# Will this change to a Trainium2 kernel pass its check?

The kernel runs 4 model parts in a row (deberta, vae, musicgen, opt350) on the 8 cores of one Trainium2 chip. It is written with Tile and Bass and kept as a source tree under src/, which a build step joins into one file. The check builds it, runs it in the instruction-level simulator with the race detector on, and compares the outputs with a reference. The source before the change passes.

## The change

~~~diff
--- a/src/common/stream.py
+++ b/src/common/stream.py
@@ -10,6 +10,7 @@
                 self.engine.dma_start(out=out, in_=in_).then_inc(sem, 16)
     def hold(self, tensor):
         self.engine.keepalive_nop([self.engine.lower_ap(tensor)])
-    def rows(self, tensor, source):
-        self.load(tensor, (tensor[:], source.rearrange("(a p) c -> p a c", p=128)))
+    def rows(self, tensor, source, first=0):
+        blocks = source.shape[0] // 128
+        self.load(tensor, (tensor[:, first:first + blocks, :], source.rearrange("(a p) c -> p a c", p=128)))
 
--- a/src/deberta/layer.py
+++ b/src/deberta/layer.py
@@ -4,9 +4,11 @@
     qkv.project(k, d)
     qkv.pick_own(k, d)
     mix_and_swap(k, d)
-def feed_forward(k, d):
+def feed_forward(k, d, load_tokens, load_up):
     out.project_out(k, d)
+    load_tokens()
     ffn.expand(k, d)
+    load_up()
     ffn.contract(k, d)
 def mix_and_swap(k, d):
     outs = [(d.gotA[:], d.mixA[:]), (d.gotB[64:128], d.mixB[64:128])]
--- a/src/musicgen/layer.py
+++ b/src/musicgen/layer.py
@@ -3,9 +3,12 @@
 def load(k, m, *names):
     for n in names:
         if n == "mem":
-            k.stream.load(m.mem, (m.mem[:], k.ins["musicgen_mem"][:, :]))
+            k.gentle.load(m.mem, (m.mem[:], k.ins["musicgen_mem"][:, :]))
         else:
-            k.stream.rows(m.w[n], k.ins["musicgen_w_" + n][:, :])
+            source, blocks = k.ins["musicgen_w_" + n], m.w[n].shape[1]
+            step = {"o": 2, "co": 2, "up": 4, "down": 2}.get(n, blocks)
+            for a in range(0, blocks, step):
+                k.gentle.rows(m.w[n], source[128 * a:128 * (a + step), :], a)
 def run(k, m, source, xT, homes, beside):
     with Exchange(k, [m.got[0][:], m.got[1][:], m.got_tail[:], m.got_rows[:], *(h[0] for h in homes)], 4 + len(homes)) as x:
         attention.to_itself(k, m, source)
--- a/src/schedule.py
+++ b/src/schedule.py
@@ -33,6 +33,7 @@
         self.consts = Consts(self.nc, self.arena, 0)
         self.sections = Sections(tc, self.nc)
         self.stream = Stream(tc, self.nc.sync, "stream", 12)
+        self.gentle = Stream(tc, self.nc.sync, "gentle", 2)
         self.start = Stream(tc, self.nc.scalar, "start", 2)
         self.side = Stream(tc, self.nc.gpsimd, "side", 4)
     def read_index(self):
@@ -42,6 +43,8 @@
 def params(k, stream, layer, prefix, names, slot):
     vectors = [(n, k.ins[prefix + n] if n != "time" else k.ins[prefix + n][0, :]) for n in names]
     return Params(k, layer, vectors, PARAMS + 512 * slot, stream)
+def between(k, m, o):
+    musicgen.load(k, m, "down")
 def beside_vae(k, d, e, m, o):
     def first():
         k.consts.cast()
@@ -49,20 +52,15 @@
             p.turn(7)
         turn_back.run(k, d)
         k.stream.hold(e.norms[0].got[:])
-        musicgen.load(k, m, "ck", "cv", "mem", "q", "k", "v")
+        opt350.load(k, o, "k_past")
     def second():
         embed.keys_of_memory(k, m)
         k.stream.hold(e.norms[1].got[:])
-        musicgen.load(k, m, "o", "cq")
+        opt350.load(k, o, "v_past")
     def third():
         k.stream.hold(e.got_x[:])
-        musicgen.load(k, m, "co", "up", "down")
-        opt350.load(k, o, "k_past")
+        opt350.load(k, o, "q", "k", "v", "o", "up")
     return first, second, third
-def beside_musicgen(k, m, o, i):
-    opt_attention.turn_keys(k, o, i)
-    k.stream.hold(m.got[i][:])
-    opt350.load(k, o, *(("q", "k", "v", "o", "up"), ("down",))[i])
 def last_stores(k, m, e, only):
     vae_output.store_output(k, e, only)
     musicgen_output.store(k, m)
@@ -89,17 +87,18 @@
         k.stream.hold(d.gotA[:])
         k.stream.hold(d.gotB[64:128])
         vae.load(k, e, "c1", "c2", *"kvqo")
+        musicgen.load(k, m, "ck", "cv", "q", "k", "v", "o", "cq")
         k.dp.turn(7)
         edges.load(k, e)
-        deberta.feed_forward(k, d)
+        deberta.feed_forward(k, d, lambda: musicgen.load(k, m, "mem", "co", "up"), lambda: between(k, m, o))
         vae.run(k, e, d.y0T, beside_vae(k, d, e, m, o))
         k.stream.hold(e.rows[:])
-        opt350.load(k, o, "v_past")
+        opt350.load(k, o, "down")
         opt_attention.clear(k, o)
         only = dict(cond=nc.sync.partition_id() == 0)
         opt_attention.turn_keys(k, o, 2)
         homes = [vae_output.home(e), deberta.home(d)]
-        musicgen.run(k, m, e.rows, o.xT, homes, lambda i: beside_musicgen(k, m, o, i))
+        musicgen.run(k, m, e.rows, o.xT, homes, lambda i: opt_attention.turn_keys(k, o, i))
         k.stream.hold(m.got_rows[:])
         deberta.store_output(k, d, only)
         ride = m.y2[:], m.y2_mine[:], "R p c -> S (R p) c"
~~~

## Review

The diff adds a second stream named gentle on nc.sync with the count 2 and moves musicgen loads ahead of deberta.feed_forward in src/schedule.py. This read starts from those hunks: where in src/schedule.py are the streams and plans made?

~~~text
$ cat -n src/schedule.py | sed -n '1,80p'
1	from contextlib import ExitStack
2	from src.common import tables
3	from src.common.arena import Arena
4	from src.common.consts import Consts
5	from src.common.map import PARAMS
6	from src.common.params import Params
7	from src.common.section import Sections
8	from src.common.stream import Stream
9	from src.common.warm import keep_warm
10	from src.deberta import layer as deberta
11	from src.deberta import load as deberta_load
12	from src.deberta import turn_back
13	from src.deberta.config import VECTORS as DEBERTA_VECTORS
14	from src.deberta.plan import Plan as DebertaPlan
15	from src.musicgen import embed
16	from src.musicgen import layer as musicgen
17	from src.musicgen import output as musicgen_output
18	from src.musicgen.config import VECTORS as MUSICGEN_VECTORS
19	from src.musicgen.plan import Plan as MusicgenPlan
20	from src.opt350 import attention as opt_attention
21	from src.opt350 import layer as opt350
22	from src.opt350.config import VECTORS as OPT_VECTORS
23	from src.opt350.plan import Plan as OptPlan
24	from src.vae import edges
25	from src.vae import layer as vae
26	from src.vae import output as vae_output
27	from src.vae.config import VECTORS as VAE_VECTORS
28	from src.vae.plan import Plan as VaePlan
29	class Kernel:
30	    def __init__(self, tc, ins, outs, stack):
31	        self.tc, self.nc, self.ins, self.outs = tc, tc.nc, ins, outs
32	        self.arena = Arena(tc, stack)
33	        self.consts = Consts(self.nc, self.arena, 0)
34	        self.sections = Sections(tc, self.nc)
35	        self.stream = Stream(tc, self.nc.sync, "stream", 12)
36	        self.start = Stream(tc, self.nc.scalar, "start", 2)
37	        self.side = Stream(tc, self.nc.gpsimd, "side", 4)
38	    def read_index(self):
39	        self.parity_v = self.nc.vector.partition_id() % 2
40	        self.rank_g = self.nc.gpsimd.partition_id()
41	        self.parity_g = self.rank_g % 2
42	def params(k, stream, layer, prefix, names, slot):
43	    vectors = [(n, k.ins[prefix + n] if n != "time" else k.ins[prefix + n][0, :]) for n in names]
44	    return Params(k, layer, vectors, PARAMS + 512 * slot, stream)
45	def beside_vae(k, d, e, m, o):
46	    def first():
47	        k.consts.cast()
48	        for p in (k.vp, k.mp, k.op):
49	            p.turn(7)
50	        turn_back.run(k, d)
51	        k.stream.hold(e.norms[0].got[:])
52	        musicgen.load(k, m, "ck", "cv", "mem", "q", "k", "v")
53	    def second():
54	        embed.keys_of_memory(k, m)
55	        k.stream.hold(e.norms[1].got[:])
56	        musicgen.load(k, m, "o", "cq")
57	    def third():
58	        k.stream.hold(e.got_x[:])
59	        musicgen.load(k, m, "co", "up", "down")
60	        opt350.load(k, o, "k_past")
61	    return first, second, third
62	def beside_musicgen(k, m, o, i):
63	    opt_attention.turn_keys(k, o, i)
64	    k.stream.hold(m.got[i][:])
65	    opt350.load(k, o, *(("q", "k", "v", "o", "up"), ("down",))[i])
66	def last_stores(k, m, e, only):
67	    vae_output.store_output(k, e, only)
68	    musicgen_output.store(k, m)
69	def run(tc, ins, outs):
70	    with ExitStack() as stack:
71	        stack.enter_context(tc.manual_schedule())
72	        k = Kernel(tc, ins, outs, stack)
73	        nc = k.nc
74	        d, e, m, o = DebertaPlan(k.arena), VaePlan(k.arena), MusicgenPlan(k.arena), OptPlan(k.arena)
75	        k.read_index()
76	        k.consts.load_eye(k.start)
77	        deberta_load.first(k, d)
78	        keep_warm(k, 4, 8, k.consts.ones)
79	        tables.load(k, tables.LN_EXP)
80	        nc.gpsimd.keepalive_nop([nc.gpsimd.lower_ap(d.x[6][:])])
~~~

The lines showed the streams at 35-37 and the plans at 74, and the printed lines stop at 80, so the order of holds around vae.load is not shown yet. The diff also changes Stream in src/common/stream.py. This read follows Stream: how does load count on its numbered semaphores, and what does hold do on the engine?

~~~text
$ cat -n src/common/stream.py | sed -n '1,40p'
1	class Stream:
2	    def __init__(self, tc, engine, name, depth):
3	        self.tc, self.engine, self.name, self.turn = tc, engine, name, 0
4	        self.ring = [tc.alloc_semaphore(f"{name}_{i}") for i in range(depth)]
5	    def load(self, tensor, *pieces):
6	        sem = self.ring[self.turn % len(self.ring)]
7	        self.turn += 1
8	        with self.tc.tile_critical(name=f"{self.name}_{self.turn}", done={(sem, 16 * len(pieces)): [tensor[:]]}):
9	            for out, in_ in pieces:
10	                self.engine.dma_start(out=out, in_=in_).then_inc(sem, 16)
11	    def hold(self, tensor):
12	        self.engine.keepalive_nop([self.engine.lower_ap(tensor)])
13	    def rows(self, tensor, source):
14	        self.load(tensor, (tensor[:], source.rearrange("(a p) c -> p a c", p=128)))
~~~

The diff also inserts musicgen.load between vae.load and deberta.feed_forward in src/schedule.py, past line 80 where the printed lines ended. This read takes the rest of that function: which holds and loads stand ahead of the moved loads, and what follows them up to the stores?

~~~text
$ cat -n src/schedule.py | sed -n '80,125p'
80	        nc.gpsimd.keepalive_nop([nc.gpsimd.lower_ap(d.x[6][:])])
81	        deberta_load.second(k, d)
82	        deberta_load.third(k, d)
83	        k.dp = params(k, k.side, "d", "deberta_", DEBERTA_VECTORS, 0)
84	        k.consts.load_rest(k.stream)
85	        k.vp = params(k, k.stream, "v", "vae_", VAE_VECTORS, 1)
86	        k.mp = params(k, k.stream, "m", "musicgen_", MUSICGEN_VECTORS, 2)
87	        k.op = params(k, k.stream, "o", "opt350_", OPT_VECTORS, 3)
88	        deberta.project_and_mix(k, d)
89	        k.stream.hold(d.gotA[:])
90	        k.stream.hold(d.gotB[64:128])
91	        vae.load(k, e, "c1", "c2", *"kvqo")
92	        k.dp.turn(7)
93	        edges.load(k, e)
94	        deberta.feed_forward(k, d)
95	        vae.run(k, e, d.y0T, beside_vae(k, d, e, m, o))
96	        k.stream.hold(e.rows[:])
97	        opt350.load(k, o, "v_past")
98	        opt_attention.clear(k, o)
99	        only = dict(cond=nc.sync.partition_id() == 0)
100	        opt_attention.turn_keys(k, o, 2)
101	        homes = [vae_output.home(e), deberta.home(d)]
102	        musicgen.run(k, m, e.rows, o.xT, homes, lambda i: beside_musicgen(k, m, o, i))
103	        k.stream.hold(m.got_rows[:])
104	        deberta.store_output(k, d, only)
105	        ride = m.y2[:], m.y2_mine[:], "R p c -> S (R p) c"
106	        opt350.run(k, o, lambda: musicgen_output.fold_rows(k, m), ride, lambda: last_stores(k, m, e, only))
~~~

Those lines showed vae.load at 91 behind the holds of d.gotA and d.gotB at 89-90; by the diff, the first of the moved loads follow at once with no hold of their own. Hazards: shared bytes with live deberta or vae tiles, partial writes of one tensor, reuse of two gentle semaphores, and a blocked sync queue. PARAMS at line 5 comes from src/common/map.py: which byte regions are set there?

~~~text
$ cat -n src/common/map.py | sed -n '1,40p'
1	PARAMS = 5_376
2	EDGES = 7_424
3	VAE_WEIGHTS = 7_936
4	MUSICGEN_WORK = VAE_WEIGHTS
5	OPT_WORK = 33_408
6	DEBERTA_UP = VAE_WEIGHTS + 40_960
7	OPT_WEIGHTS = DEBERTA_UP
8	MUSICGEN_DOWN = OPT_WEIGHTS + 16_384
9	DEBERTA_DOWN = DEBERTA_UP + 36_864
10	VAE_WORK = DEBERTA_DOWN
11	DEBERTA_TOKENS = DEBERTA_DOWN + 36_864
12	OPT_DOWN = DEBERTA_TOKENS
13	OPT_TURNED = DEBERTA_TOKENS + 8_192
14	HOME_1 = DEBERTA_TOKENS + 18_432
15	DEBERTA_HEADS = DEBERTA_TOKENS + 30_720
16	MUSICGEN_WEIGHTS = DEBERTA_HEADS
~~~

The map showed MUSICGEN_WEIGHTS equal to DEBERTA_HEADS, and MUSICGEN_DOWN lying 16,384 above DEBERTA_UP, so the moved weights lie on deberta's bytes. The names of the deberta and musicgen plans stand in lines 14 and 19 of src/schedule.py. Where does the musicgen plan place each weight loaded before and inside feed_forward?

~~~text
$ cat -n src/musicgen/plan.py | sed -n '1,60p'
1	from src.common.arena import BF, F32
2	from src.common.map import MUSICGEN_DOWN, MUSICGEN_WEIGHTS, MUSICGEN_WORK
3	from src.musicgen.config import DIM, HB, HID, KB, MB, MEM, T, TAIL
4	class Plan:
5	    def __init__(self, arena):
6	        at, o = arena.place, MUSICGEN_WEIGHTS
7	        self.w = {n: at(f"m_w_{n}", [128, KB, 128], BF, o + 2_048 * i) for i, n in enumerate(("q", "k", "v", "cq"))}
8	        o += 8_192
9	        self.w |= {n: at(f"m_w_{n}", [128, MB, 128], BF, o + 1_536 * i) for i, n in enumerate(("ck", "cv"))}
10	        o += 3_072
11	        self.w |= {n: at(f"m_w_{n}", [128, KB, DIM], BF, o + 16_384 * i) for i, n in enumerate(("o", "co"))}
12	        o += 32_768
13	        self.w["up"] = at("m_w_up", [128, KB, HID], BF, o)
14	        self.mem = at("m_mem", [128, MEM], BF, o + 8_192)
15	        self.memT = at("m_memT", [128, MB, T], BF, o + 9_728)
16	        self.ckT = at("m_ckT", [128, T], BF, o + 11_264)
17	        self.cv = at("m_cv", [128, 128], BF, o + 11_520)
18	        self.w["down"] = at("m_w_down", [128, HB, DIM], BF, MUSICGEN_DOWN)
19	        o = MUSICGEN_WORK
20	        self.x = at("m_x", [T, DIM], F32, o)
21	        self.xn = at("m_xn", [T, DIM], BF, o + 4_096)
22	        self.hT = at("m_hT", [128, KB, T], BF, o + 6_144)
23	        o += 8_192
24	        self.qT = at("m_qT", [128, T], BF, o)
25	        self.kT = at("m_kT", [128, T], BF, o + 256)
26	        self.v = at("m_v", [128, 128], BF, o + 512)
27	        self.s = at("m_s", [T, 2, T], F32, o + 768)
28	        self.p = at("m_p", [T, 2, T], BF, o + 1_792)
29	        self.pT = at("m_pT", [T, 2, T], BF, o + 2_304)
30	        self.mix = [at(f"m_mix{i}", [128, T], BF, o + 2_816 + 256 * i) for i in range(2)]
31	        self.got = [at(f"m_got{i}", [128, 8, T], BF, o + 3_328 + 2_048 * i) for i in range(2)]
32	        self.small = at("m_small", [128, 24], F32, o + 7_424)
33	        self.soft = at("m_soft", [128, 4, 2], F32, o + 7_520)
34	        o += 7_552
35	        self.hid = at("m_hid", [128, HB, T], BF, o)
36	        self.part = at("m_part", [T, DIM], BF, o + 1_024)
37	        self.tail = at("m_tail", [128, KB, TAIL], BF, o + 3_072)
38	        self.got_tail = at("m_got_tail", [128, 8, KB * TAIL], BF, o + 3_456)
39	        self.xT_tail = at("m_xT_tail", [128, KB, TAIL], F32, o + 6_528)
40	        o += 7_296
41	        self.got_rows = at("m_got_rows", [128, DIM], BF, o)
42	        self.y2_mine = at("m_y2_mine", [16, DIM], BF, MUSICGEN_WORK + 6_144)
43	        self.y2 = at("m_y2", [128, DIM], BF, MUSICGEN_WORK + 4_096)
~~~

The musicgen plan showed q, k, v, cq, ck, cv, o, co, up and mem stacked from MUSICGEN_WEIGHTS and down alone at MUSICGEN_DOWN. The map puts DEBERTA_HEADS at that first base and DEBERTA_UP and DEBERTA_DOWN around the second. DebertaPlan is imported in line 14 of src/schedule.py: which deberta tiles, live in feed_forward, lie on those bytes?

~~~text
$ cat -n src/deberta/plan.py | sed -n '1,60p'
1	from src.common.arena import BF, F32
2	from src.common.map import DEBERTA_DOWN, DEBERTA_TOKENS, DEBERTA_UP, VAE_WORK
3	from src.deberta.config import HALF, HB, KB, MINE, QUERIES, TOKENS, WINDOW
4	class Plan:
5	    def __init__(self, arena):
6	        at = arena.place
7	        self.w_up = [at(f"d_w_up{i}", [128, KB, 768], BF, DEBERTA_UP + 9_216 * i) for i in range(4)]
8	        self.w_down = [at(f"d_w_down{i}", [128, 6, KB * 128], BF, DEBERTA_DOWN + 9_216 * i) for i in range(4)]
9	        o = DEBERTA_TOKENS
10	        self.xT = at("d_xT", [128, KB, TOKENS], BF, o)
11	        self.x = [at(f"d_x{i}", [128, KB * 128], BF, o + 15_360 + 1_536 * i) for i in range(10)]
12	        self.s = [at(f"d_s{i}", [128, TOKENS], F32, o + 15_360 + 5_120 * i) for i in range(2)]
13	        self.p = [at(f"d_p{i}", [128, TOKENS], BF, o + 25_600 + 2_560 * i) for i in range(2)]
14	        o += 30_720
15	        self.w_qkv = [at(f"d_w_{n}", [128, KB, 192], BF, o + 2_304 * i) for i, n in enumerate("qkv")]
16	        o += 6_912
17	        self.kT = [at(f"d_kT{i}", [128, TOKENS], BF, o + 2_560 * i) for i in range(2)]
18	        o += 5_120
19	        self.qT = [at(f"d_qT{i}", [128, QUERIES], BF, o + 1_280 * i) for i in range(2)]
20	        self.v = at("d_v", [128, TOKENS // 128, 192], BF, o + 2_560)
21	        self.mix = at("d_mix", [128, 5, 192], BF, o + 6_400)
22	        o += 8_320
23	        self.win = [at(f"d_win{h}", [128, WINDOW], BF, o + 4_608 * h) for h in range(3)]
24	        o += 13_824
25	        self.pT = [at(f"d_pT{i}", [128, 10, 128], BF, o + 2_560 * i) for i in range(2)]
26	        self.xqT = at("d_xqT", [128, KB, QUERIES], BF, o)
27	        o += 7_680
28	        self.mixA = at("d_mixA", [128, 8, HALF], BF, o)
29	        self.mixB = at("d_mixB", [128, 8, HALF], BF, o + 1_280)
30	        self.gotA = at("d_gotA", [128, 8, HALF], BF, o + 2_560)
31	        self.gotB = at("d_gotB", [128, 8, HALF], BF, o + 3_840)
32	        o += 5_120
33	        self.small = at("d_small", [128, 15, 4], F32, o)
34	        self.b_rows = at("d_b_rows", [3, 192], BF, o + 256)
35	        self.b = at("d_b", [128, 6], F32, o + 640)
36	        o += 672
37	        self.w_oA = at("d_w_oA", [128, 4, KB * 128], BF, o)
38	        self.w_oB = at("d_w_oB", [128, 2, KB * 128], BF, o + 6_144)
39	        o += 9_216
40	        self.xoT = at("d_xoT", [128, KB, MINE], BF, o)
41	        self.end = o + 1_920
42	        o = DEBERTA_TOKENS
43	        self.z = at("d_z", [128, KB, MINE], F32, o)
44	        self.work = at("d_work", [128, KB, MINE], F32, o + 3_840)
45	        self.x1 = at("d_x1", [128, KB, MINE], F32, o + 7_680)
46	        self.x1b = [at(f"d_x1b{b}", [128, MINE], BF, o + 13_440 + 320 * b) for b in range(KB)]
47	        o += 15_360
48	        self.sq = at("d_sq", [128, KB, MINE], BF, o + 10_240)
49	        self.zb = at("d_zb", [128, KB, MINE], BF, o + 12_160)
50	        self.hid = at("d_hid", [128, HB, MINE], BF, o)
51	        self.stat = at("d_stat", [128, MINE], F32, DEBERTA_TOKENS + 11_520)
52	        self.y0T = at("d_y0T", [128, 4, MINE], BF, o + 8_320)
53	        self.y0T_rest = at("d_y0T_rest", [128, KB - 4, MINE], BF, o + 9_600)
54	        self.y0 = at("d_y0", [HALF, 2, KB * 128], BF, o)
55	        self.home = at("d_home", [HALF, 8, 2, KB * 128], BF, VAE_WORK)
~~~

The deberta plan showed w_qkv, kT, qT, v, mix and win under the first musicgen batch, mixA to w_oA under co, up and mem, and w_up[1] and w_up[2] under down. The diff also moves k_past, v_past, q, k, v, o, up and down of opt350 earlier, and OptPlan is named in line 23 of src/schedule.py. Where does that plan place them?

~~~text
$ cat -n src/opt350/plan.py | sed -n '1,50p'
1	from src.common.arena import BF, F32
2	from src.common.map import OPT_DOWN, OPT_TURNED, OPT_WEIGHTS, OPT_WORK
3	from src.opt350.config import B, DIM, HB, HID, KB, PAST
4	class Plan:
5	    def __init__(self, arena):
6	        at, o = arena.place, OPT_WEIGHTS
7	        self.w = {n: at(f"o_w_{n}", [128, KB, 128], BF, o + 2_048 * i) for i, n in enumerate("qkv")}
8	        self.w["o"] = at("o_w_o", [128, DIM], BF, o + 6_144)
9	        self.w["up"] = at("o_w_up", [128, KB, HID], BF, o + 8_192)
10	        self.w["down"] = at("o_w_down", [128, HB, DIM], BF, OPT_DOWN)
11	        self.k_past = at("o_k_past", [128, B // 2, 2, 128], BF, o + 24_576)
12	        self.v_past = at("o_v_past", [128, B // 2, 2, 128], BF, o + 30_720)
13	        self.kT = at("o_kT", [128, B // 2, 2, 128], BF, OPT_TURNED)
14	        o = OPT_WORK
15	        self.xT = at("o_xT", [128, KB, B], BF, o)
16	        self.q = at("o_q", [128, B], F32, o + 384)
17	        self.k = at("o_k", [128, B], F32, o + 480)
18	        self.v = at("o_v", [128, B], F32, o + 576)
19	        self.q_two = at("o_q_two", [128, B, 2], F32, o + 672)
20	        self.qk = at("o_qk", [128, B, 2], F32, o + 864)
21	        self.q_diag = at("o_q_diag", [128, B, 2 * B], BF, o + 1_056)
22	        o += 3_360
23	        self.p = at("o_p", [2 * B, PAST + 1], F32, o)
24	        self.p16 = at("o_p16", [2 * B, PAST], BF, o + 544)
25	        self.pT = at("o_pT", [128, 2, 2 * B], BF, o + 1_216 + 6_912)
26	        self.new = at("o_new", [2 * B, B], F32, o + 896)
27	        self.small = at("o_small", [128, 4], F32, o + 992)
28	        self.ones = at("o_ones", [128, 1], F32, o + 1_024)
29	        self.vnew = at("o_vnew", [128, B], F32, o + 1_056)
30	        self.mix = at("o_mix", [128, B], BF, o + 1_152)
31	        self.part = [at(f"o_part{i}", [128, KB, B], BF, o + 1_216 + 384 * i) for i in range(2)]
32	        self.got = [at(f"o_got{i}", [128, 8, KB * B], BF, o + 1_984 + 3_072 * i) for i in range(2)]
33	        o += 8_320
34	        self.z = at("o_z", [128, KB, B], F32, o)
35	        self.work = at("o_work", [128, KB, B], F32, o + 768)
36	        self.x1 = at("o_x1", [128, KB, B], F32, o + 1_536)
37	        self.sq = at("o_sq", [128, KB, B], BF, o + 2_304)
38	        self.zb = at("o_zb", [128, KB, B], BF, OPT_WORK + 2_400)
39	        self.x1b = at("o_x1b", [128, KB, B], BF, o + 2_688)
40	        self.stat = at("o_stat", [128, B], F32, o + 3_072)
41	        self.hid = at("o_hid", [128, HB, B], BF, o + 3_264)
42	        self.y = at("o_y", [B, DIM], BF, OPT_WORK)
~~~

The opt350 plan showed q, k, v, o and up from OPT_WEIGHTS, k_past and v_past 24,576 and 30,720 above it, and down at OPT_DOWN. The diff context in src/deberta/layer.py shows mix_and_swap sending d.mixA into d.gotA, and co now lands on mixA right after project_out. What in that file waits for the outgoing read of mixA and mixB to finish?

~~~text
$ cat -n src/deberta/layer.py | sed -n '1,60p'
1	from src.common.exchange import Exchange
2	from src.deberta import attention, ffn, out, qkv
3	def project_and_mix(k, d):
4	    qkv.project(k, d)
5	    qkv.pick_own(k, d)
6	    mix_and_swap(k, d)
7	def feed_forward(k, d):
8	    out.project_out(k, d)
9	    ffn.expand(k, d)
10	    ffn.contract(k, d)
11	def mix_and_swap(k, d):
12	    outs = [(d.gotA[:], d.mixA[:]), (d.gotB[64:128], d.mixB[64:128])]
13	    with Exchange(k, [out for out, _ in outs], 2) as x:
14	        incs = []
15	        send = lambda: incs.append(x.send(len(incs), *outs[len(incs)], rearrange="R p S t -> S p R t"))
16	        attention.attend(k, d, send)
17	        send()
18	        for i in range(2):
19	            x.wait(i, incs[i], outs[i][0])
20	def home(d):
21	    return d.home[:], lambda rank: d.home[:, rank], d.y0[:]
22	def store_output(k, d, only):
23	    out, start = k.outs[0], k.nc.sync.dma_start
24	    near = out[0:256, :].rearrange("(p r t) c -> p t r c", p=2, r=8)
25	    far = out[256:1280, :].rearrange("(a p b t) c -> p b t a c", a=4, p=2, b=2)
26	    for p in range(2):
27	        start(out=near[p], in_=d.home[0:16, :, p, :], **only)
28	        for b in range(2):
29	            start(out=far[p, b], in_=d.home[16:80, b:8:2, p, :], **only)
~~~

Those lines showed that mix_and_swap waits at 18-19 with x.wait on what arrives in gotA and gotB; they name no wait for the sends to leave mixA and mixB. Exchange is imported in line 1 of src/deberta/layer.py. Does its send, wait or exit order a later write over the source, for instance co over mixA, behind the outgoing copy?

~~~text
$ cat -n src/common/exchange.py | sed -n '1,80p'
1	from concourse import bass, mybir
2	from concourse.libnrt import PhysicalAddress, get_dma_mask_from_physical, logical_to_physical_core_id
3	GROUPS = [list(range(8))]
4	NODES = 256
5	BY_SENDER = "R p c -> S p R c"
6	class Exchange:
7	    def __init__(self, k, outs, sems):
8	        self.k = k
9	        self.collective = k.tc.collective(replica_groups=GROUPS, shared_outs=outs, sems=sems)
10	    def __enter__(self):
11	        self.cc = self.collective.__enter__()
12	        return self
13	    def __exit__(self, *error):
14	        return self.collective.__exit__(*error)
15	    def send(self, i, out, in_, **pattern):
16	        return self.cc.remote_dma_broadcast_einops(out, in_, remote_sem=self.cc.sems[i], **pattern)
17	    def wait(self, i, inc, out, hold=False):
18	        self.cc.wait_inc(self.cc.sems[i], inc, acquire=[out], block_collective=hold)
19	    def gather(self, i, out, in_, pattern=BY_SENDER, hold=False):
20	        self.wait(i, self.send(i, out, in_, repeat=pattern), out, hold)
21	    def scatter(self, i, out, in_, pattern, **sizes):
22	        self.wait(i, self.send(i, out, in_, rearrange=pattern, sizes=sizes or None), out)
23	    def arms(self):
24	        return self.k.tc.SwitchCoreId([mybir.EngineType.Pool], n=NODES)
25	    def hand_over(self, i, out, in_):
26	        for arm in self.arms():
27	            rank = arm.logical % 8
28	            if rank < 2:
29	                there = out[64 * rank:64 * rank + 64]
30	                self.cc.remote_dma_fused([transfer(there, in_, self.cc.sems[i], **to) for to in every_core(arm)])
31	        self.cc.wait_inc(self.cc.sems[i], 2 * 2, acquire=[out])
32	    def collect(self, i, homes):
33	        for arm in self.arms():
34	            rank = arm.logical % 8
35	            for j, (_, slot, source) in enumerate(homes):
36	                self.cc.remote_dma(slot(rank), source, remote_sem=self.cc.sems[i + j], **address(arm, 0, 16))
37	            if rank == 0:
38	                for j, (buffer, _, _) in enumerate(homes):
39	                    self.cc.wait_inc(self.cc.sems[i + j], 4 * 16 + 4 * 8, acquire=[buffer])
40	def address(arm, rank, engines, taken=0):
41	    to = logical_to_physical_core_id(arm.logical - arm.logical % 8 + rank, arm.node_id_4, trn_type="TRN2")
42	    pa = PhysicalAddress.from_phys(to, node_id=arm.node_id_4)
43	    free = get_dma_mask_from_physical(arm.pa.phys, to) & ~taken
44	    mine = [e for e in range(16) if free >> e & 1][:engines]
45	    return dict(pid=pa.pnc, routing_id=pa.rid, dma_engine_mask=sum(1 << e for e in mine))
46	def transfer(out, in_, sem, pid, routing_id, dma_engine_mask):
47	    to = bass.Dst(out, rid=routing_id, pnc=pid, write_sem=sem.sem)
48	    return bass.RemoteDMATransfer(dma_engine_mask=dma_engine_mask, srcs=[in_], dsts=[to], alu_op=bass.HOSTGEN_ALU_COPY)
49	def every_core(arm):
50	    taken, keywords = 0, {}
51	    for rank in (4, 5, 6, 7, 0, 1, 2, 3):
52	        keywords[rank] = address(arm, rank, 2, taken)
53	        taken |= keywords[rank]["dma_engine_mask"]
54	    assert taken == 0xFFFF
55	    return [keywords[rank] for rank in range(8)]
~~~

Exchange passes only a remote_sem in send, and wait acquires only the arriving tensor, so the ordering of co over mixA, and the reuse of gentle_0 and gentle_1 by partial loads, rest on the library behind tile_critical and collective. From stream.py line 8 and exchange.py lines 9-18: where does lib/concourse define the done handling and the release of a source?

~~~text
$ grep -rnE 'def (tile_critical|_?collective|wait_inc|remote_dma_broadcast_einops|remote_dma|keepalive_nop|tile_release|critical)\b|local_sem|done: |done\.items|shared_outs:|class TileCritical|class Collective' lib/concourse
(library or docs, not printed)
~~~

The grep pointed to lib/concourse/tile_rust.pyi, where lines 828 and 849-854 hold the note on sends and tile_critical with its done argument. What does the text around 828-900 say of repeated done entries for one tile and reused semaphores?

~~~text
$ cat -n lib/concourse/tile_rust.pyi | sed -n '822,900p'
(library or docs, not printed)
~~~

The stub at lines 849-855 gave only the signature of tile_critical, so the lines did not show how a done semaphore is reused or how two done entries for one tile add up. The diff leaves gentle with two semaphores for a dozen or more loads, with weights in pieces. What do the pages under docs say of done and repeated counts?

~~~text
$ grep -rnE 'done=|`done`|done semaphore|done.*(reuse|again|critical|count)|tile_critical.*(wait|semaphore|reuse|clear|reset)' docs
(library or docs, not printed)
~~~

The docs grep pointed to lines 147 and 261 of programming-models/02-tile.md: values count from a section's entry, sections may share a semaphore, whole tiles are listed, and Tile's clock tracks the done semaphores. The wait of a second piece on the first was not shown word for word. Placement of the vae tiles stays unread. Does the check on the changed kernel bear out a pass?

## Verdict

1. The change loads musicgen and opt350 weights earlier; those of musicgen go, some in pieces, through gentle with two semaphores on nc.sync. 2. Before, musicgen's loads and opt350's k_past and v_past stood behind holds of vae tiles, and opt350's other weights behind holds of m.got; now musicgen's loads rest on program order after deberta's readers and on Tile's tracking, while the opt350 loads still stand behind holds of vae tiles. 3. Bytes: MUSICGEN_WEIGHTS is 7936+40960+36864+36864+30720 = 153344. The first batch ends at 153344+8192+3072+16384 = 180992; d.mixA starts at 153344+6912+5120+8320+13824+7680 = 195200. It overlies w_qkv, kT, qT, v, mix and win. co, up and mem reach mixA through w_oA and come after project_out. 4. down starts at 48896+16384 = 65280, on w_up[1] and w_up[2], after expand. 5. Outgoing copies: exchange.py line 16 gives no local_sem; that co waits for the send from mixA is likely, though no printed line shows it. 6. Pieces and reuse: stream.py line 8 lists the whole tile each time; the Tile page lets sections share a semaphore with counts from entry. A later piece likely waits for the earlier one. 7. Queue: the waits read point back in program order, so a cycle is unlikely. 8. Open: src/vae/plan.py was not read. opt350 down now precedes musicgen's use of e.rows, and v_past, q, k, v, o and up are loaded beside vae; a vae tile on those bytes would be a bad read. The map gives vae other bases, so this weighs less than a pass.

Forecast: passes.

## The check

~~~text
tile_stack_deberta_vae_musicgen_opt350.py: 48 modules, 1987 lines
Relative error of output 0 in the simulator: 2.821e-03
Relative error of output 1 in the simulator: 3.840e-03
Relative error of output 2 in the simulator: 4.702e-03
Relative error of output 3 in the simulator: 8.836e-03
1 passed
~~~

## What the pass rests on

The check passed with all four outputs within error, so the pieces, the two gentle semaphores and the unread vae tiles did no harm in that run. The order in src/deberta/layer.py, project_out first and then mem, co and up, likely carries the most. Which lines in src/deberta read gotA, gotB, w_oA and w_oB?

~~~text
$ grep -rnE 'gotA|gotB|w_oA|w_oB|xoT|load_tokens|load_up' src/deberta
src/deberta/layer.py:7:def feed_forward(k, d, load_tokens, load_up):
src/deberta/layer.py:9:    load_tokens()
src/deberta/layer.py:11:    load_up()
src/deberta/layer.py:14:    outs = [(d.gotA[:], d.mixA[:]), (d.gotB[64:128], d.mixB[64:128])]
src/deberta/plan.py:30:        self.gotA = at("d_gotA", [128, 8, HALF], BF, o + 2_560)
src/deberta/plan.py:31:        self.gotB = at("d_gotB", [128, 8, HALF], BF, o + 3_840)
src/deberta/plan.py:37:        self.w_oA = at("d_w_oA", [128, 4, KB * 128], BF, o)
src/deberta/plan.py:38:        self.w_oB = at("d_w_oB", [128, 2, KB * 128], BF, o + 6_144)
src/deberta/plan.py:40:        self.xoT = at("d_xoT", [128, KB, MINE], BF, o)
src/deberta/load.py:24:    k.stream.load(d.w_oA, (d.w_oA[:], rows[0:128]))
src/deberta/load.py:25:    k.stream.load(d.w_oB, *((d.w_oB[64 * odd:64 * odd + 64], rows[128:192, odd:4:2]) for odd in range(2)))
src/deberta/qkv.py:124:    own = d.xoT[:].rearrange("p a (h t) -> p a h t", h=2)
src/deberta/out.py:12:        slots = d.gotB[:].rearrange("p (j r) t -> p j (r t)", j=2)
src/deberta/out.py:15:                nc.tensor.matmul(k.arena.bank(m)[:, 0:MINE], d.w_oA[:, g, 128 * m:128 * m + 128], d.gotA[:, 2 * g:2 * g + 2, :], start=g == 0, stop=False)
src/deberta/out.py:20:                mm = nc.tensor.matmul(k.arena.bank(m)[:, 0:MINE], d.w_oB[:, j, 128 * m:128 * m + 128], slots[:, j, 160:320], start=False, stop=j == 1)
src/deberta/out.py:22:            ready.append(residual(k, s, m, "b_o", d.xoT, d))
src/deberta/out.py:32:        s.pe.last(d.gotA, d.gotB, d.w_oA, d.w_oB, d.zb, d.sq, k.consts.ones, k.consts.eye)
src/deberta/out.py:35:        s.dve.last(d.gotB, d.xoT, d.z, d.work, d.sq, d.stat, d.x1, k.dp.cols)
~~~

The grep answered with src/deberta/out.py lines 15 and 20, where nc.tensor.matmul reads d.w_oA, d.gotA and d.w_oB, and line 32, which lists d.gotA, d.gotB and d.w_oA. By the two plans, m_w_up and m_mem lie over gotA, gotB and w_oA. What does the check say when load_tokens stands before project_out?

The place of load_tokens behind out.project_out likely guards the bytes that m_w_up and m_mem share with d_gotA, d_gotB and d_w_oA. In that order Tile sees the matmuls of out.py as earlier readers, and the weights likely wait for them. With the two lines exchanged, the weights come first in the traced order, nothing should hold them back for project_out, and its matmuls likely find musicgen bytes where gotA and w_oA should be. The kernel should fail with a read of SBUF that now belongs to another tensor.

~~~diff
--- a/src/deberta/layer.py
+++ b/src/deberta/layer.py
@@ -5,8 +5,8 @@
     qkv.pick_own(k, d)
     mix_and_swap(k, d)
 def feed_forward(k, d, load_tokens, load_up):
+    load_tokens()
     out.project_out(k, d)
-    load_tokens()
     ffn.expand(k, d)
     load_up()
     ffn.contract(k, d)
~~~

The build should succeed, and the simulator likely stops at a matmul of project_out that reads d_gotA or d_w_oA, with a message that the bytes were last written through m_w_up or m_mem.

~~~text
tile_stack_deberta_vae_musicgen_opt350.py: 48 modules, 1987 lines
E   concourse.bass_interp.WorkerFailure: Worker process crashed during simulation: 1 (exit code 1), 2 (exit code 1), 3 (exit code 1), 5 (exit code 1), 6 (exit code 1), 7 (exit code 1), 8 (exit code 1)
E   Worker 1 raised RuntimeError: Attempt to read data for sbuf tensor timed_kernel/d_gotB_143 (id: 54) accessed memory that's potentially conflicting with
E     - timed_kernel/m_w_up_227 (debug: Some(OpDebugInfo(OpDebugInfoData { op_name: None, tensorizer_id: None, filename: Some("tile_stack_deberta_vae_musicgen_opt350.py"), lineno: Some(59), bass_funcname: Some("common_arena__Arena.place"), kernel_name: Some("test_tile_stack_deberta_vae_musicgen_opt350:timed_kernel"), 
E    [len(self.mem_ids) = 211]
E   caused by RuntimeError: in instruction I-1689: OpDebugInfo(OpDebugInfoData { op_name: None, tensorizer_id: None, filename: Some("tile_stack_deberta_vae_musicgen_opt350.py"), lineno: Some(917), bass_funcname: Some("deberta_out__project_out"), kernel_name: Some("test_tile_stack_deberta_vae_musicgen_opt350:timed_kernel"), 
E   (The other workers' errors are in this exception's `raised`, and on stderr.)
1 failed
~~~

## Why

In src/deberta/layer.py the changed feed_forward calls load_tokens, which loads mem, co and up, after out.project_out. By the two plans and src/common/map.py, m_w_up starts at 197376, below d_gotA at 197760, and shares bytes with d_gotA, d_gotB and d_w_oA, which src/deberta/out.py reads. The changed kernel passed. With the two calls exchanged and nothing else altered, worker 1 failed in project_out, reading d_gotB in memory potentially conflicting with m_w_up. This bears out that the place of load_tokens matters. The runs do not isolate the two gentle semaphores, the pieces, the place of load_up, the send from mixA or the opt350 loads.

To carry away: this kernel passed with mem, co and up loaded after project_out in program order, and failed with the three loaded before it.

Read before the verdict: src/schedule.py:1-80, src/common/stream.py:1-40, src/schedule.py:80-125, src/common/map.py:1-40, src/musicgen/plan.py:1-60, src/deberta/plan.py:1-60, src/opt350/plan.py:1-50, src/deberta/layer.py:1-60, src/common/exchange.py:1-80, lib/concourse/tile_rust.pyi:822-900.
